# Will this change to a Trainium2 kernel pass its check?

The kernel runs 3 model parts in a row (fnetb, mingru, cerebras) on the 8 cores of one Trainium2 chip. It is written with Tile and Bass and kept as a source tree under src/, which a build step joins into one file. The check builds it, runs it in the instruction-level simulator with the race detector on, and compares the outputs with a reference. The source before the change passes.

## The change

~~~diff
--- a/src/cerebras/mix.py
+++ b/src/cerebras/mix.py
@@ -30,5 +30,7 @@
     wait(c.POOL, c.dve, mixed)
     c.links.gather(c.links.mix, mem["all_mix"][:], mem["mix_t"][:], settle=False, read=c.links.mix_sent)
     wait(c.POOL, *c.links.mix_sent.now)
+    c.links.let_go(c.links.dense, (0,))
+    c.marks["dense"] = c.links.dense, c.links.dense.arrives(1)
     c.holds(c.pool, mem["mix_t"], mem["all_mix"])
 
--- a/src/cerebras/out.py
+++ b/src/cerebras/out.py
@@ -27,6 +27,7 @@
     wait(c.POOL, c.dve, v)
     c.links.gather(c.links.x, mem["all_x"][:], x[:], read=c.links.x_sent)
     c.marks["x sent"] = c.links.x_sent.now
+    c.links.let_go(c.links.dense, range(1, 8))
     c.holds(c.dve, x, mem["x_own"], c.bank[0])
     c.holds(c.pool, x, mem["all_x"])
 
--- a/src/common/exchange.py
+++ b/src/common/exchange.py
@@ -21,6 +21,7 @@
         self.pair, self.shared = ([tick(f"{n}{e}") for e in range(k)] for n, k in (("pair", 5), ("shared", 3)))
         self.ends, self.mix, self.x = (tick(n) for n in ("ends_in", "mix_in", "x_in"))
         self.mix_sent, self.x_sent = tick("mix_sent"), tick("x_sent")
+        self.dense = tick("dense")
         self.shares = tick("shares_in")
         self.rows, self.stats, self.slices = (tick(n) for n in ("rows_in", "stats_in", "slices_in"))
         self.block_sent, self.rows_sent = tick("block_sent"), tick("rows_sent")
@@ -67,8 +68,10 @@
         to = by(arm, rank)
         self.core.POOL.remote_dma(theirs, mine, arrived.sem, self.read.sem, **to)
         return engines(to)
+    def let_go(self, tick, ranks):
+        self.arms(lambda arm, rank: 0, lambda rank: self.core.POOL.nop().then_inc(tick.sem, 1) if rank in ranks else None, settle=False)
     def pass_on(self, tick):
-        self.arms(lambda arm, rank: 0, lambda rank: self.core.POOL.nop().then_inc(tick.sem, 1) if rank < 2 else None, settle=False)
+        self.let_go(tick, (0, 1))
         tick.arrives(1)
         return tick.now
     def fan_out(self, arrived, theirs, mine):
--- a/src/common/ready.py
+++ b/src/common/ready.py
@@ -1,5 +1,4 @@
 from src.common import ring
-from src.common.tick import wait
 def warm(core, n):
     ident, out = core.mem["ident"][:], ring.take(core, 4 + core.keys.n % 4)[:].rearrange("p (f n) -> p f n", f=4)
     for _ in range(n // 4):
@@ -14,14 +13,6 @@
 def spare(core):
     core.dve.by(core.DVE.memset(core.mem["spare"][:], 0.0))
     core.holds(core.dve, core.mem["spare"])
-def enter(core):
-    c, spare, hello = core, core.mem["spare"], core.mem["hello"]
-    c.dve.by(c.DVE.memset(spare[:, 2:3], 0.0))
-    wait(c.POOL, c.pool, c.pool.by(c.POOL.memset(spare[:, 3:4], 0.0)))
-    c.last.by(c.SP.dma_start(out=hello[0:1, 0:8], in_=c.ins["cerebras_b_down"].rearrange("(o d) -> o d", o=1)[:, 0:8]), 16)
-    c.holds(c.dve, spare)
-    c.holds(c.pool, spare)
-    c.holds(c.last, hello)
 def preload(core, function):
     c, spare = core, core.mem["spare"]
     c.act.by(c.ACT.activation(spare[:, 1:2], spare[:, 0:1], function))
--- a/src/plan.py
+++ b/src/plan.py
@@ -32,6 +32,6 @@
     rows += [*gates[1:3], shallow, *gates[3:], *keys(3, 6), *y, *o, *keys(6, 10), *early(0, 2), deep, *keys(10, 15), *gated[:2], ("steps sent",)]
     rows += [*gated[2:], shallow, *keys(15, 18), ("third sum sent",), *keys(18, 24), *gated_down, *early(2, 5), deep, *early(5, 8), shallow]
     rows += [*heads[:3], ("block sent",), *heads[3:4], ("rows sent",), *heads[4:], *later(8, 16)]
-    rows += [*dense[:7], ("x sent",), *dense[7:]]
+    rows += [*dense[:4], ("dense",), *dense[4:6], ("x sent",), *dense[6:]]
     core.stream.list(rows)
 
--- a/src/schedule.py
+++ b/src/schedule.py
@@ -7,7 +7,7 @@
 from src.common.core import Core
 from src.common.flip import flip
 from src.common.held import Late, Places, slots
-from src.common.ready import enter, pad, preload, spare, warm
+from src.common.ready import pad, preload, spare, warm
 from src.common.tick import wait
 from src.fnetb import angles, columns, config as fnetb, down, finish, tables, tokens, up
 from src.mingru import blocks, carry, config as mingru, gates, out, scan, sides, trail, up as gated
@@ -19,19 +19,17 @@
     c.turned, c.keys, c.pairs, c.scanned = [], Keys(c), 0, [0, 0]
     c.parts = [[c.nc.dram_tensor(f"gather{i}{h}", [4, 128, 768], BF) for h in (0, 1)] for i in (0, 1)]
     c.third = c.nc.dram_tensor("gather2", [128, 1536], BF)
-    rows = lambda ap, h, g: ap.rearrange("(g h a b) d -> h a g (b d)", g=4, h=2, b=4)[h, :, g : g + 2]
-    wide = lambda ap, g: ap.rearrange("g (a b) d -> a g (b d)", b=4)[:, g : g + 2]
-    halves = lambda i: [(rows(outs[i][:, :], h, g), wide(part[:, :, :], g)) for h, part in enumerate(c.parts[i]) for g in (0, 2)]
-    with c.section("to the mix"):
+    with c.section("all layers"):
         fnet_layer(c)
         gates_part(c)
         hand_over(c, gated_part(c))
         attention(c)
-    store(c, halves(0))
-    with c.section("dense"):
         dense_part(c)
-    store(c, halves(1))
-    store(c, [(outs[2][:, :], c.third[:, :])])
+    rows = lambda ap, h, g: ap.rearrange("(g h a b) d -> h a g (b d)", g=4, h=2, b=4)[h, :, g : g + 2]
+    wide = lambda ap, g: ap.rearrange("g (a b) d -> a g (b d)", b=4)[:, g : g + 2]
+    stores = [(rows(outs[i][:, :], h, g), wide(part[:, :, :], g)) for i, parts in enumerate(c.parts) for h, part in enumerate(parts) for g in (0, 2)]
+    for some in (stores, [(outs[2][:, :], c.third[:, :])]):
+        store(c, some)
 def store(c, pairs):
     for arm in c.tc.SwitchCoreId([mybir.EngineType.SP], n=128):
         if arm.logical % 8 == 0:
@@ -177,6 +175,7 @@
     preload(c, F.Exp)
     multiplied = scores.multiply(c, q, heads.key(c, ready))
     residual(c)
+    send_rows(c, 1, (0,), mem["rows"])
     scored = scores.cached(c, c.keys, q)
     new = scores.new(c, multiplied)
     c.stream.pump()
@@ -184,17 +183,15 @@
     v = heads.value(c)
     ready = weights.columns(c, d, a)
     mixed = mix.whole(c, ready, spread, v)
+    preload(c, F.Sqrt)
     mix.exchange(c, mixed)
+    c.stream.pump()
+def dense_part(c):
+    output.exchange(c, output.project(c))
+    c.stream.pump()
     c.holds(c.pool, *c.parts[0])
-    c.stream.pump()
-def dense_part(c):
-    enter(c)
-    preload(c, F.Sqrt)
-    output.exchange(c, output.project(c))
-    c.stream.pump()
     a, d = sums.send(c, 4, blocks.product(c, 1, c.gated))
     c.second_read = [(c.act, a), (c.dve, d)]
-    send_rows(c, 1, (0,), c.mem["rows"])
     c.stream.pump()
     warm(c, 16)
     ready = widen.flip(c, widen.normalize(c))
@@ -204,7 +201,7 @@
     send_rows(c, 1, (1,), c.mem["keep"])
     warm(c, 12)
     dense.exchange(c, dense.shares(c, ready))
-    c.holds(c.pool, c.parts[1][1])
+    c.holds(c.pool, *c.parts[1])
     warm(c, 30)
     last.finish(c, dense.total(c), c.third)
 
~~~

## Review

The change merges two sections into one, drops the function enter, adds a tick named dense released by let_go, and moves send_rows and the stores. The old order is a section named to the mix, a store of halves(0), a section named dense with the rest, then the stores of halves(1) and third. This look asks what order the functions ahead of attention issue.

~~~text
$ cat -n src/schedule.py | sed -n '81,160p'
81	def turn_over(c, e, ready, eps, centred, xt, gain, bias=None, keep=None, idle=0, function=None, flips="", padding=0):
82	    pieces = norm.halves(c)
83	    counted = norm.stats(c, pieces, eps, centred, ready, keep, quick=True, between=lambda: c.keys.flip(flips[:1]))
84	    c.keys.flip(flips[1:])
85	    pad(c, padding)
86	    warm(c, idle)
87	    if centred:
88	        d, a = norm.scale(c, pieces, centred, counted)
89	        flipped = flip(c, xt, [(c.dve, d), (c.act, a)], c.mem["rows"], c.mem["ident"], gain, bias)
90	    else:
91	        flipped = flip(c, xt, [(c.dve, norm.diagonal(c, counted)), (c.act, c.kept)], keep, c.mem["diag"], gain)
92	    preload(c, function)
93	    warm(c, 12)
94	    return sums.share(c, e, xt, flipped)
95	def gates_part(c):
96	    mem = c.mem
97	    summed = sums.receive(c, 1)
98	    c.stream.pump()
99	    c.keys.flip("a")
100	    kept = finish.rows(c, summed)
101	    c.keys.flip("aaaaaa")
102	    counted = finish.mean_square(c, kept, mingru.EPS)
103	    c.keys.flip("a")
104	    pad(c, 26)
105	    warm(c, 26)
106	    flipped = flip(c, mem["xt1"], [(c.dve, norm.diagonal(c, counted))], mem["keep"], mem["diag"], mingru.GAIN)
107	    ready = sums.share(c, 1, mem["xt1"], flipped)
108	    send_rows(c, 0, (0, 1), mem["keep"])
109	    c.holds(c.dve, mem["keep"])
110	    c.holds(c.act, mem["keep"])
111	    preload(c, F.Sigmoid)
112	    gates.forget_and_feed(c, mem["xt1"], 0, ready[0])
113	    begun = sides.begin(c, mem["xt1"])
114	    gates.forget_and_feed(c, mem["xt1"], 1, ready[1])
115	    joined = carry.join(c, scan.ends(c))
116	    sided = sides.end(c, mem["xt1"], begun)
117	    carry.exchange(c, joined)
118	    c.stream.pump()
119	    c.late = Late(c.ACT, c.rank_on_act)
120	    prepared = trail.prepare(c, sided)
121	    c.keys.flip("aaaaaadd")
122	    received = carry.receive(c)
123	    c.keys.flip("aaaaaaaa")
124	    counts = trail.trail(c, carry.combine(c, received), prepared)
125	    c.stream.pump()
126	    product = lambda s: out.product(c, s, "go", 6, lambda f: (c.dve, counts[s, f]), "out_bias")
127	    sums.send(c, 2, product(1))
128	    c.marks["third sum sent"] = c.sum_sent
129	    c.stream.pump()
130	    preload(c, F.Sqrt)
131	    product(0)
132	def gated_part(c):
133	    mem = c.mem
134	    c.keys.flip("ada")
135	    summed = sums.receive(c, 2)
136	    c.stream.pump()
137	    wait(c.ACT, *c.rows_sent)
138	    ready = turn_over(c, 2, summed, mingru.EPS, False, mem["xt0"], mingru.MLP_GAIN, keep=mem["keep"], idle=12, function=F.Silu, flips="aa", padding=18)
139	    counts = gated.up(c, mem["xt0"], ready)
140	    preload(c, F.Sqrt)
141	    c.stream.pump()
142	    sums.send(c, 3, blocks.product(c, 0, counts), s=0)
143	    c.marks["block sent"] = c.links.pass_on(c.links.block_sent)
144	    c.stream.pump()
145	    c.keys.flip("adadadadadadada")
146	    return counts
147	def hand_over(c, counts):
148	    summed = sums.receive(c, 3)
149	    rows = c.mem["rows"]
150	    counted = norm.stats(c, norm.halves(c), cerebras.EPS, True, summed, keep=rows, quick=True)
151	    c.gated = counts
152	    wait(c.POOL, *c.links.cast.now)
153	    wait(c.POOL, c.act, c.kept)
154	    c.links.fan_out(c.links.rows, c.mem["row_in"][:], lambda h: rows[64 * h : 64 * h + 64])
155	    wait(c.POOL, *counted[1])
156	    stat = c.mem["stat"][:, 0:4]
157	    c.links.fan_out(c.links.stats, c.mem["stat_in"][:, 0:4], lambda h: stat[64 * h : 64 * h + 64])
158	    c.marks["rows sent"] = c.links.pass_on(c.links.rows_sent)
159	    c.stream.pump()
160	    c.holds(c.pool, *c.names("rows", "row_in", "stat", "stat_in"))
~~~

This look asks how src/common/exchange.py defines ticks, arms, pass_on and gather, and which semaphores each one increments.

~~~text
$ cat -n src/common/exchange.py | sed -n '1,80p'
1	from concourse.libnrt import PhysicalAddress
2	from concourse.replica_groups import get_dma_mask_from_physical, logical_to_physical_core_id
3	from src.common.tick import Tick, wait
4	ARMS = 128
5	def route(arm, rank):
6	    there = PhysicalAddress.from_phys(logical_to_physical_core_id(arm.logical - arm.logical % 8 + rank))
7	    return dict(pid=there.pnc, routing_id=there.rid, dma_engine_mask=get_dma_mask_from_physical(arm.pa.phys, there.phys))
8	def engines(to):
9	    return bin(to["dma_engine_mask"]).count("1")
10	def share_out(arm, rank):
11	    to, narrow = route(arm, rank), min(route(arm, r)["dma_engine_mask"] for r in range(8))
12	    if to["dma_engine_mask"] != narrow:
13	        to["dma_engine_mask"] &= ~narrow
14	    assert engines(to) == 8, to
15	    return to
16	class Links:
17	    def __init__(self, core):
18	        tick = lambda name: Tick(core.tc, name, fresh=True)
19	        self.core = core
20	        self.sent, self.lent, self.cast, self.read = (tick(n) for n in ("sent", "lent", "cast", "read"))
21	        self.pair, self.shared = ([tick(f"{n}{e}") for e in range(k)] for n, k in (("pair", 5), ("shared", 3)))
22	        self.ends, self.mix, self.x = (tick(n) for n in ("ends_in", "mix_in", "x_in"))
23	        self.mix_sent, self.x_sent = tick("mix_sent"), tick("x_sent")
24	        self.shares = tick("shares_in")
25	        self.rows, self.stats, self.slices = (tick(n) for n in ("rows_in", "stats_in", "slices_in"))
26	        self.block_sent, self.rows_sent = tick("block_sent"), tick("rows_sent")
27	        self.hello = tick("hello")
28	        self.root = [[tick(f"root{i}{h}") for h in range(2 if i == 1 else 1)] for i in range(3)]
29	        self.reads = dict.fromkeys(range(8), 0)
30	        self.waited = dict.fromkeys(range(8), 0)
31	    def to_pair(self, arrived, read, theirs, mine):
32	        c = self.core
33	        for arm in c.POOL.switch_core_id(n=ARMS):
34	            c.POOL.remote_dma(theirs, mine, arrived.sem, read.sem, **route(arm, arm.logical % 8 ^ 1))
35	        arrived.arrives(16)
36	        read.arrives(16)
37	        return c.pool.by(c.POOL.nop())
38	    def gather(self, arrived, theirs, mine, settle=True, pattern="R p f -> S p R f", read=None):
39	        c, G, read = self.core, self.core.POOL, read or self.cast
40	        G.remote_dma_broadcast_einops(theirs, mine, arrived.sem, read.sem, repeat=pattern)
41	        read.arrives(G.remote_dma_broadcast_local_sem_inc)
42	        arrived.arrives(16)
43	        if settle:
44	            wait(G, *read.now)
45	        c.pool.by(G.nop())
46	    def deal(self, arrived, theirs, mine):
47	        c, G = self.core, self.core.POOL
48	        G.remote_dma_broadcast_einops(theirs, mine, arrived.sem, self.cast.sem, rearrange="R p (S f) -> S p R f")
49	        self.cast.arrives(G.remote_dma_broadcast_local_sem_inc)
50	        arrived.arrives(16)
51	        wait(G, *self.cast.now)
52	        c.pool.by(G.nop())
53	    def arms(self, send, landed=None, settle=True):
54	        c, after = self.core, dict(self.reads)
55	        for arm in c.POOL.switch_core_id(n=ARMS):
56	            rank = arm.logical % 8
57	            after[rank] = self.reads[rank] + send(arm, rank)
58	            if landed:
59	                if settle and after[rank] > self.waited[rank]:
60	                    c.POOL.wait_ge(self.read.sem, after[rank])
61	                landed(rank)
62	        self.reads = after
63	        if landed and settle:
64	            self.waited = dict(after)
65	        return c.pool.by(c.POOL.nop())
66	    def transfer(self, arm, rank, arrived, theirs, mine, by=route):
67	        to = by(arm, rank)
68	        self.core.POOL.remote_dma(theirs, mine, arrived.sem, self.read.sem, **to)
69	        return engines(to)
70	    def pass_on(self, tick):
71	        self.arms(lambda arm, rank: 0, lambda rank: self.core.POOL.nop().then_inc(tick.sem, 1) if rank < 2 else None, settle=False)
72	        tick.arrives(1)
73	        return tick.now
74	    def fan_out(self, arrived, theirs, mine):
75	        to = lambda rank: range(rank, 8, 2) if rank < 2 else ()
76	        self.arms(lambda arm, rank: sum(self.transfer(arm, r, arrived, theirs, mine(rank), share_out) for r in to(rank)))
77	        arrived.arrives(8)
78	    def swap(self, arrived, theirs, mine):
79	        send = lambda arm, rank: sum(self.transfer(arm, r, arrived, theirs(rank % 2), mine(r)) for r in (rank, rank ^ 1))
80	        return self.arms(send, lambda rank: self.core.POOL.wait_ge(arrived.sem, 32))
~~~

src/schedule.py lines 147 to 160 show rows sent and the holds on rows; exchange.py lines 38 to 45 show gather waiting on its read tick when settle is true, and lines 53 to 65 show arms with settle false leaving reads unwaited. This look asks what order attention and dense_part issue.

~~~text
$ cat -n src/schedule.py | sed -n '161,225p'
161	def residual(c):
162	    x_slice, row_in = c.mem["x_slice"], c.mem["row_in"]
163	    wait(c.POOL, *c.links.rows.now)
164	    c.sliced = c.links.swap(c.links.slices, lambda h: x_slice[64 * h : 64 * h + 64, :], lambda r: row_in[:, 192 * (r % 4) : 192 * (r % 4) + 192])
165	    c.holds(c.pool, row_in, x_slice)
166	def attention(c):
167	    mem = c.mem
168	    c.stream.pump()
169	    c.keys.flip("adad")
170	    assert c.keys.n == BANKS
171	    c.stream.pump()
172	    normalized = intake.normalize(c)
173	    warm(c, 8)
174	    ready = intake.flip(c, normalized)
175	    warm(c, 6)
176	    q = heads.query(c, ready)
177	    preload(c, F.Exp)
178	    multiplied = scores.multiply(c, q, heads.key(c, ready))
179	    residual(c)
180	    scored = scores.cached(c, c.keys, q)
181	    new = scores.new(c, multiplied)
182	    c.stream.pump()
183	    d, a, spread = weights.rows(c, scored, new)
184	    v = heads.value(c)
185	    ready = weights.columns(c, d, a)
186	    mixed = mix.whole(c, ready, spread, v)
187	    mix.exchange(c, mixed)
188	    c.holds(c.pool, *c.parts[0])
189	    c.stream.pump()
190	def dense_part(c):
191	    enter(c)
192	    preload(c, F.Sqrt)
193	    output.exchange(c, output.project(c))
194	    c.stream.pump()
195	    a, d = sums.send(c, 4, blocks.product(c, 1, c.gated))
196	    c.second_read = [(c.act, a), (c.dve, d)]
197	    send_rows(c, 1, (0,), c.mem["rows"])
198	    c.stream.pump()
199	    warm(c, 16)
200	    ready = widen.flip(c, widen.normalize(c))
201	    preload(c, F.Gelu_apprx_tanh)
202	    blocks.second(c)
203	    wait(c.POOL, *c.dve.now)
204	    send_rows(c, 1, (1,), c.mem["keep"])
205	    warm(c, 12)
206	    dense.exchange(c, dense.shares(c, ready))
207	    c.holds(c.pool, c.parts[1][1])
208	    warm(c, 30)
209	    last.finish(c, dense.total(c), c.third)
~~~

The earlier lines of exchange.py stop at swap, so to_root is still unseen. This look asks how to_root sends rows, which read counts it adds, and whether it waits for its local reads or for arrival before it returns.

~~~text
$ cat -n src/common/exchange.py | sed -n '78,140p'
78	    def swap(self, arrived, theirs, mine):
79	        send = lambda arm, rank: sum(self.transfer(arm, r, arrived, theirs(rank % 2), mine(r)) for r in (rank, rank ^ 1))
80	        return self.arms(send, lambda rank: self.core.POOL.wait_ge(arrived.sem, 32))
81	    def to_root(self, arrived, theirs, mine, ranks=range(8)):
82	        G, count = self.core.POOL, 12 * len(ranks)
83	        send = lambda arm, rank: self.transfer(arm, 0, arrived, theirs(rank), mine) if rank in ranks else 0
84	        return self.arms(send, lambda rank: G.wait_ge(arrived.sem, count) if rank == 0 else None)
85	    def greet(self, after):
86	        c, t = self.core, self.core.mem["hello"]
87	        v = c.dve.by(c.DVE.memset(t[:, 0:8], 0.0))
88	        wait(c.POOL, c.dve, v)
89	        wait(c.POOL, *after)
90	        send = lambda arm, rank: self.transfer(arm, rank ^ 1, self.hello, t[:, 8:16], t[:, 0:8])
91	        def landed(rank):
92	            c.POOL.wait_ge(self.hello.sem, 16)
93	            if rank >= 2:
94	                c.POOL.nop().then_inc(self.block_sent.sem, 1)
95	                c.POOL.nop().then_inc(self.rows_sent.sem, 1)
96	        self.arms(send, landed)
97	        c.holds(c.dve, t)
98	        c.holds(c.pool, t)
~~~

This look asks which tables src/plan.py places, and which rows precede the gates named block sent, rows sent and x sent.

~~~text
$ cat -n src/plan.py | sed -n '1,80p'
1	from src.cerebras import config as cerebras_config
2	from src.cerebras import plan as cerebras
3	from src.common import columns, consts, shared
4	from src.common.stream import LITTLE, MUCH
5	from src.common.tick import wait
6	from src.fnetb import config as fnetb_config
7	from src.fnetb import plan as fnetb
8	from src.mingru import config as mingru_config
9	from src.mingru import plan as mingru
10	def place(core):
11	    for table in (consts.PLAN, columns.PLAN, shared.PLAN, fnetb.TENSORS, mingru.TENSORS, cerebras.TENSORS):
12	        core.mem.plan(table)
13	    core.columns.list(core.early, fnetb_config.COLUMNS)
14	    core.columns.list(core.small, mingru_config.COLUMNS + cerebras_config.COLUMNS)
15	    core.columns.list(core.small, cerebras_config.PAIRED, 256)
16	def stream(core):
17	    ins, values = core.ins, core.mem["values"]
18	    keys = lambda first, last: cerebras.keys(ins, first, last)
19	    early = lambda a, b: cerebras.values(ins, values, a, b, "values, first half")
20	    later = lambda a, b: cerebras.values(ins, values, a, b, "values, second half")
21	    first = (("gain_row", "fnetb_g_b0"), ("bias_row", "fnetb_b_b0"), ("down_bias", "fnetb_b_m0down"))
22	    last = (("out_bias", "mingru_b_o"), ("v_bias", "cerebras_b_v"), ("o_bias", "cerebras_b_o"), ("end_bias", "cerebras_b_down"))
23	    early_rows = core.columns.loads(0) + [lambda v=v: consts.put(core, core.early, *v) for v in first]
24	    small = core.columns.loads(1) + core.columns.loads(2) + [lambda v=v: consts.put(core, core.last, *v) for v in last]
25	    tables, up, down, gates, sides = fnetb.tables(ins), fnetb.up(ins), fnetb.down(ins), mingru.gates(ins), mingru.sides(ins)
26	    gated, gated_down, heads, dense = mingru.up(ins), mingru.down(ins), cerebras.heads(ins), cerebras.dense(ins)
27	    first, y, o = [*up, *down, *keys(0, 3), *gates[:1]], sides[:3], sides[3:]
28	    rows = [lambda: wait(core.SP, *core.table[2].now), *tables, *early_rows, *(row for pair in zip(first, small) for row in pair), *first[len(small) :]]
29	    rows.insert(rows.index(down[3]), lambda: core.stream.keep(MUCH))
30	    rows.insert(rows.index(up[3]), ("first sum sent",))
31	    deep, shallow = (lambda: core.stream.keep(MUCH)), (lambda: core.stream.keep(LITTLE))
32	    rows += [*gates[1:3], shallow, *gates[3:], *keys(3, 6), *y, *o, *keys(6, 10), *early(0, 2), deep, *keys(10, 15), *gated[:2], ("steps sent",)]
33	    rows += [*gated[2:], shallow, *keys(15, 18), ("third sum sent",), *keys(18, 24), *gated_down, *early(2, 5), deep, *early(5, 8), shallow]
34	    rows += [*heads[:3], ("block sent",), *heads[3:4], ("rows sent",), *heads[4:], *later(8, 16)]
35	    rows += [*dense[:7], ("x sent",), *dense[7:]]
36	    core.stream.list(rows)
~~~

The new tick is awaited through marks by the stream. src/plan.py line 35 shows x sent standing after dense[:7], and to_root at exchange.py lines 82 to 84 shows the root waiting for 12 per sending rank. This look asks how the stream evaluates a marker row.

~~~text
$ cat -n src/common/stream.py | sed -n '1,80p'
1	import math
2	from src.common.arena import REGION
3	from src.common.tick import Tick, wait, waits
4	UNIT, UNITS, PARTS = 512, REGION["ring"][1] // 512, 9
5	LITTLE, MUCH = 1200e3, 1600e3
6	RUN = 2048
7	PART = 2048
8	def cut(out, source):
9	    shape = out.shape
10	    n, d = (1, shape[1]) if len(shape) == 2 else shape[1:]
11	    run = RUN if 2 * d > RUN else None
12	    if len(shape) == 2:
13	        k = -(-2 * d // PART)
14	        return [(out[:, i * d // k : (i + 1) * d // k], source[:, i * d // k : (i + 1) * d // k], run) for i in range(k)]
15	    if run:
16	        return [(out[:, i, :], source[:, i, :], run) for i in range(n)]
17	    step = -(-n // -(-2 * n * d // PART))
18	    return [(out[:, i : min(i + step, n), :], source[:, i : min(i + step, n), :], None) for i in range(0, n, step)]
19	class Load:
20	    def __init__(self, name, source, shape, units, at):
21	        self.name, self.source, self.shape, self.units, self.at = name, source, shape, units, at
22	        self.tensor, self.landed, self.freed = None, [], None
23	class Stream:
24	    def __init__(self, core):
25	        self.core, self.ticks = core, [Tick(core.tc, f"load{i}") for i in range(PARTS)]
26	        self.rows, self.loads, self.by_name, self.next, self.head, self.issued = [], [], {}, 0, 0, 0
27	        self.flown, self.flying, self.most = [], [], LITTLE
28	        self.placed = {}
29	    def list(self, rows):
30	        for row in rows:
31	            if callable(row) or len(row) != 4:
32	                self.rows.append(row)
33	                continue
34	            name, source, shape, units = row
35	            if self.head % UNITS + units > UNITS:
36	                self.head += UNITS - self.head % UNITS
37	            load = Load(name, source, shape, units, self.head)
38	            self.head += units
39	            self.rows.append(load)
40	            self.loads.append(load)
41	            self.by_name[name] = load
42	    def keep(self, most):
43	        self.most = most
44	    def pump(self):
45	        while self.next < len(self.rows) and self.write(self.rows[self.next]):
46	            self.next += 1
47	    def write(self, row):
48	        c = self.core
49	        if isinstance(row, Load):
50	            return self.ring_load(row)
51	        if callable(row):
52	            row()
53	            return True
54	        if len(row) == 1:
55	            if row[0] in c.marks:
56	                wait(c.SP, *c.marks[row[0]])
57	            return row[0] in c.marks
58	        if row[4] not in c.free:
59	            return False
60	        self.placed[row[0]] = self.fly(row[3], row[1], row[2], c.free[row[4]])
61	        return True
62	    def fly(self, out, source, tensor, free):
63	        c, raised = self.core, []
64	        for to, piece, run in cut(out, source):
65	            tick, size = self.ticks[len(self.flown) % PARTS], 2 * math.prod(to.shape)
66	            while len(self.flying) == PARTS or sum(self.flying) + size > self.most:
67	                wait(c.SP, *self.flown[-len(self.flying)])
68	                self.flying.pop(0)
69	            self.flying.append(size)
70	            waits(c.SP, free)
71	            self.flown.append((tick, tick.by(c.SP.dma_start(out=to, in_=piece, max_dma_last_dim=run), 16)))
72	            raised.append(self.flown[-1])
73	            c.holds(tick, tensor)
74	        return raised
75	    def ring_load(self, load):
76	        c, i = self.core, self.issued
77	        over = [x for x in self.loads[:i] if x.at < load.at + load.units - UNITS and x.at + x.units > load.at - UNITS]
78	        if any(x.freed is None for x in over):
79	            return False
80	        load.tensor = c.mem.place(load.name, "ring", load.at % UNITS * UNIT, load.shape)
~~~

This look asks what a section opens and closes in Tile and what holds and names do.

~~~text
$ cat -n src/common/core.py | sed -n '1,80p'
1	from src.common.arena import Arena
2	from src.common.columns import Columns
3	from src.common.exchange import Links
4	from src.common.stream import Stream
5	from src.common.tick import Tick
6	class Core:
7	    def __init__(self, tc, ins, outs):
8	        self.tc, self.nc, self.ins, self.outs = tc, tc.nc, ins, outs
9	        nc = tc.nc
10	        self.PE, self.ACT, self.DVE, self.POOL, self.SP = nc.tensor, nc.scalar, nc.vector, nc.gpsimd, nc.sync
11	        self.pe, self.act, self.dve, self.pool = (Tick(tc, n) for n in ("pe", "act", "dve", "pool"))
12	        self.first, self.early, self.small, self.last = (Tick(tc, n) for n in ("first", "early", "small", "last"))
13	        self.table = [Tick(tc, f"table{i}") for i in range(7)]
14	        self.mem = Arena(nc)
15	        self.bank = self.mem.banks
16	        self.columns = Columns(self)
17	        self.stream = Stream(self)
18	        self.links = Links(self)
19	        self.listed = [self.pe, self.act, self.dve, self.pool, self.first, self.early, self.small, self.last]
20	        self.listed += self.table + self.stream.ticks
21	        self.together = [self.first, self.early, self.small, self.last, *self.table]
22	        self.free = {}
23	        self.marks = {}
24	        self.evacuated = [[] for _ in range(8)]
25	        self.kept = 0
26	        self.held = {}
27	    def section(self, name):
28	        return Section(self, name)
29	    def holds(self, tick, *tensors):
30	        assert tick.n > tick.base, tick.name
31	        self.held.update({(id(t), tick.name): (tick, tick.n, t) for t in tensors})
32	    def names(self, *names):
33	        return [self.mem[n] for n in names]
34	class Section:
35	    def __init__(self, core, name):
36	        self.core, self.name = core, name
37	    def __enter__(self):
38	        c = self.core
39	        for t in c.listed:
40	            t.base, t.seen = t.n, {}
41	        self.done, c.held = {}, {}
42	        self.ctx = c.tc.tile_critical(name=self.name, done=self.done)
43	        return self.ctx.__enter__()
44	    def __exit__(self, *error):
45	        c = self.core
46	        for tick, n, t in c.held.values():
47	            n = tick.n if tick in c.together else n
48	            self.done.setdefault((tick.sem, n - tick.base), []).append(t[:])
49	        for t in c.listed:
50	            if t.n > t.base:
51	                self.done.setdefault((t.sem, t.n - t.base), [])
52	        return self.ctx.__exit__(*error)
~~~

The diff for src/cerebras/out.py and mix.py showed the new releases; their surroundings are unseen. This look asks which waits stand before the x gather in out.py, and what the project function reads.

~~~text
$ cat -n src/cerebras/out.py | sed -n '1,50p'
1	from src.common.arena import BF
2	from src.common.ready import warm
3	from src.common.tick import wait
4	def project(core):
5	    c, mem, out = core, core.mem, core.bank[0][:, 0:192]
6	    w = c.stream.use("co")
7	    wait(c.PE, c.pool, c.sliced)
8	    c.PE.matmul(out, lhsT=mem["ident"][:], rhs=mem["x_slice"][:], start=True, stop=False)
9	    c.PE.matmul(out, lhsT=mem["ones"][:], rhs=mem["o_bias"][:], start=False, stop=False)
10	    warm(c, 40)
11	    wait(c.PE, *c.links.mix.now)
12	    for head in range(12):
13	        g, i = divmod(head, 3)
14	        lhsT = mem["all_mix"][:, 2 * g : 2 * g + 2, :].rearrange("p r (b h) -> p h (r b)", h=3)[:, i]
15	        ins = c.PE.matmul(out, lhsT=lhsT, rhs=w[:, head, :], start=False, stop=head == 11)
16	    v = c.pe.by(ins)
17	    c.stream.free("co")
18	    c.holds(c.pe, *c.names("ident", "x_slice", "ones", "o_bias", "all_mix"), c.bank[0])
19	    return v
20	def exchange(core, summed):
21	    c, mem, x = core, core.mem, core.mem["x_sent"]
22	    out = c.bank[0][:, 0:192]
23	    wait(c.DVE, c.pe, summed)
24	    c.DVE.tensor_copy(x[:, 0:96].bitcast(BF), out)
25	    v = c.dve.by(c.DVE.bn_stats(x[:, 96:102], out))
26	    c.dve.by(c.DVE.tensor_copy(mem["x_own"][:], out))
27	    wait(c.POOL, c.dve, v)
28	    c.links.gather(c.links.x, mem["all_x"][:], x[:], read=c.links.x_sent)
29	    c.marks["x sent"] = c.links.x_sent.now
30	    c.holds(c.dve, x, mem["x_own"], c.bank[0])
31	    c.holds(c.pool, x, mem["all_x"])
~~~

The diff puts core 0's release after the wait on mix_sent in mix.py. This look asks what mix.whole and mix.exchange read and write before that, and which tiles they hold.

~~~text
$ cat -n src/cerebras/mix.py | sed -n '1,50p'
1	from src.common.tick import wait, waits
2	def new(core, spread, valued):
3	    c, mem = core, core.mem
4	    wait(c.PE, c.dve, spread)
5	    wait(c.PE, c.act, valued)
6	    for i in range(3):
7	        to = c.bank[1][:, 0:192].rearrange("p (b h) -> p h b", h=3)[:, i]
8	        ins = c.PE.matmul(to, lhsT=mem["new_v"][:, 128 * i : 128 * i + 128], rhs=mem["spread"][:, i, :], start=False, stop=i == 2, skip_group_check=True)
9	    return ins
10	def whole(core, ready, spread, valued):
11	    c, mem, out = core, core.mem, core.bank[1]
12	    order = [(i, half) for half in (0, 1) for i in (0, 1, 2)] + [(i, half) for i in range(3, 16) for half in (0, 1)]
13	    for i, half in order:
14	        wait(c.PE, c.dve, ready[half])
15	        waits(c.PE, c.stream.placed[f"value{i}"])
16	        for q in range(3 * i, 3 * i + 3):
17	            for s in (2 * half, 2 * half + 1):
18	                lhsT, rhs = mem["values"][:, q, 128 * s : 128 * s + 128], mem["weights_t"][:, s, 4 * q : 4 * q + 4]
19	                c.PE.matmul(out[:, 4 * q : 4 * q + 4], lhsT=lhsT, rhs=rhs, start=q == s == 0, stop=False, skip_group_check=True)
20	    ins = new(c, spread, valued)
21	    wait(c.DVE, c.pe, c.pe.by(ins))
22	    v = c.dve.by(c.DVE.tensor_copy(mem["mix_t"][:], out[:, 0:192]))
23	    c.holds(c.pe, *c.names("new_v", "spread", "values", "weights_t"), out)
24	    c.holds(c.dve, mem["mix_t"], out)
25	    return v
26	def exchange(core, mixed):
27	    c, mem = core, core.mem
28	    waits(c.POOL, [c.links.sent.now, c.links.lent.now])
29	    wait(c.POOL, *c.links.ends.now)
30	    wait(c.POOL, c.dve, mixed)
31	    c.links.gather(c.links.mix, mem["all_mix"][:], mem["mix_t"][:], settle=False, read=c.links.mix_sent)
32	    wait(c.POOL, *c.links.mix_sent.now)
33	    c.holds(c.pool, mem["mix_t"], mem["all_mix"])
~~~

The lines read show Section rebasing the listed ticks at line 40 of core.py. This look asks what sums.send does for exchange 4.

~~~text
$ cat -n src/common/sums.py | sed -n '1,70p'
1	from src.common.tick import wait
2	def product(core, s, terms):
3	    c, counts = core, []
4	    for h in (0, 1):
5	        for i, (lhsT, rhs, ready) in enumerate(terms):
6	            if ready:
7	                wait(c.PE, *ready)
8	            ins = c.PE.matmul(c.bank[2 * s + h][:, 0:384], lhsT=lhsT, rhs=rhs(h), start=i == 0, stop=i == len(terms) - 1)
9	        counts.append(c.pe.by(ins))
10	    c.holds(c.pe, c.bank[2 * s], c.bank[2 * s + 1])
11	    return counts
12	def copy(core, s, out, counts):
13	    c = core
14	    wait(c.ACT, c.pe, counts[0])
15	    a = c.act.by(c.ACT.copy(out[:, 0:384], c.bank[2 * s][:, 0:384]))
16	    wait(c.DVE, c.pe, counts[1])
17	    d = c.dve.by(c.DVE.tensor_copy(out[:, 384:768], c.bank[2 * s + 1][:, 0:384]))
18	    c.holds(c.act, out, c.bank[2 * s])
19	    c.holds(c.dve, out, c.bank[2 * s + 1])
20	    return a, d
21	def send(core, e, counts, s=1):
22	    c, out, into = core, core.mem["send"], core.mem[f"recv{e}"]
23	    for eng in (c.ACT, c.DVE):
24	        wait(eng, *c.links.sent.now)
25	    a, d = copy(c, s, out, counts)
26	    wait(c.POOL, c.act, a)
27	    wait(c.POOL, c.dve, d)
28	    c.sum_sent = c.pool, c.links.to_pair(c.links.pair[e], c.links.sent, into[:], out[:])
29	    c.holds(c.pool, into, out)
30	    return a, d
31	def receive(core, e):
32	    c, counts, came = core, [], core.mem[f"recv{e}"]
33	    wait(c.PE, *c.links.pair[e].now)
34	    for h in (0, 1):
35	        ins = c.PE.matmul(c.bank[h][:, 0:384], lhsT=c.mem["ident"][:], rhs=came[:, 384 * h : 384 * h + 384], start=False, stop=True, skip_group_check=True)
36	        counts.append((c.pe, c.pe.by(ins)))
37	    c.holds(c.pe, came, c.mem["ident"], c.bank[0], c.bank[1])
38	    return counts
39	def share(core, e, xt, ready):
40	    c = core
41	    for tick, n in ready:
42	        wait(c.POOL, tick, n)
43	    c.links.to_pair(c.links.shared[e], c.links.lent, xt[:, 1], xt[:, 0])
44	    c.holds(c.pool, xt)
45	    return [ready, [c.links.shared[e].now]]
~~~

This look asks which cerebras tiles lie at which offsets, in particular x_sent, x_own, all_x, mix_t and all_mix, and the dense weight sizes.

~~~text
$ cat -n src/cerebras/plan.py | sed -n '1,60p'
1	from src.common.arena import BF, F32
2	TENSORS = {
3	    "v_bias": ("const", 5440, (1, 384), BF), "o_bias": ("const", 6208, (1, 192), BF), "ones32": ("const", 6592, (128, 1), F32),
4	    "quarter": ("const", 6624, (128, 192), BF),
5	    "flipped_keys": ("keys", 0, (128, 192, 128), BF), "values": ("values", 0, (128, 48, 512), BF),
6	    "row_in": ("act", 16896, (64, 768), BF), "rows_in": ("act", 23040, (64, 768), BF), "stat_in": ("act", 39584, (64, 8), F32),
7	    "all_mix": ("act", 26112, (128, 8, 192), BF),
8	    "all_x": ("act", 18432, (128, 8, 102), F32), "x_sent": ("act", 29600, (128, 102), F32), "h_t": ("act", 3072, (128, 12, 64), BF), "q_t": ("act", 4608, (128, 192), BF),
9	    "k_t": ("act", 4992, (128, 192), BF), "qk": ("act", 5376, (128, 192), F32), "new_v": ("act", 36608, (64, 384), BF),
10	    "spread": ("act", 37376, (64, 3, 64), BF), "scores": ("act", 0, (128, 192), F32), "weights": ("act", 768, (64, 384), BF),
11	    "fourfold": ("act", 23040, (64, 3, 4, 128), BF), "weights_t": ("act", 34656, (128, 4, 192), BF), "mix_t": ("act", 36192, (128, 192), BF),
12	    "x_own": ("act", 37760, (128, 192), F32), "end_bias": ("act", 30368, (1, 192), BF),
13	    "x_slice": ("act", 30752, (128, 192), BF), "peak": ("act", 31136, (64, 16), F32), "y_own": ("act", 31200, (128, 192), BF),
14	    "wide_rows": ("act", 31584, (128, 1536), BF), "h2_t": ("act", 0, (128, 12, 128), BF), "hidden3": ("act", 3072, (128, 6, 128), BF),
15	    "shares": ("act", 6144, (128, 1536), BF), "came": ("act", 26112, (128, 8, 192), BF),
16	}
17	def by_pairs(source, n):
18	    return source.rearrange("b h s e -> (b h s e)").rearrange("(q p x) -> p q x", p=128, x=128 * n)
19	def keys(ins, first, last):
20	    source = by_pairs(ins["cerebras_k_past"], 8)
21	    return [(f"key{i}", source[:, i, :], (128, 1024), 4) for i in range(first, last)]
22	def values(ins, tensor, first, last, key):
23	    source = by_pairs(ins["cerebras_v_past"], 4)
24	    return [(f"value{i}", source[:, 3 * i : 3 * i + 3, :], tensor, tensor[:, 3 * i : 3 * i + 3, :], key) for i in range(first, last)]
25	def heads(ins):
26	    twos = lambda name: ins[name].rearrange("(k u p c) d -> k p u (c d)", p=128, u=2, c=2)
27	    return [(f"c{n}{k}", twos(f"cerebras_w_{n}")[k], (128, 2, 768), 6) for n in "qkv" for k in range(3)]
28	def chunk(loads, j):
29	    return loads[j // 4][:, j // 2 % 2, 384 * (j % 2) : 384 * (j % 2) + 384]
30	def dense(ins):
31	    up = ins["cerebras_w_up"].rearrange("(k c p) d -> k p c d", p=128, c=2)
32	    down = ins["cerebras_w_down"]
33	    rows = [("co", ins["cerebras_w_o"].rearrange("(c p) d -> p c d", p=128), (128, 12, 192), 9)]
34	    return rows + [(f"cu{k}", up[k], (128, 2, 768), 6) for k in range(6)] + [(f"cd{k}", down[128 * k : 128 * k + 128, :], (128, 1536), 6) for k in range(6)]
~~~

Offsets of shared tiles such as recv1 to recv3 decide the overlaps with all_x. This look asks what src/common/shared.py lists for the act region.

~~~text
$ cat -n src/common/shared.py | sed -n '1,20p'
1	from src.common.arena import BF, F32
2	PLAN = {
3	    "xt0": ("act", 0, (128, 2, 6, 128), BF), "xt1": ("act", 3072, (128, 2, 6, 128), BF), "hidden": ("act", 6144, (128, 12, 256), BF),
4	    "send": ("act", 12288, (128, 768), BF), "rows": ("act", 13824, (128, 768), BF), "keep": ("act", 15360, (128, 768), BF),
5	    **{f"recv{e}": ("act", 16896 + 1536 * e, (128, 768), BF) for e in range(4)},
6	    "stat": ("act", 39424, (128, 8), F32), "raw": ("act", 39456, (128, 12), F32), "spare": ("act", 39520, (128, 8), F32),
7	    "recv4": ("act", 34656, (128, 768), BF), "own": ("act", 38528, (128, 2, 128), BF),
8	    "square_sums": ("act", 39552, (128, 2), F32), "diag": ("act", 13824, (128, 128), BF),
9	}
~~~

This hands in the forecast and asks whether the check agrees.

## Verdict

1. The change merges two sections, removes enter, sends rows earlier, delays stores of parts[0], and adds the tick dense.
2. Before, the boundary rebased ticks (core.py 39-40) and ordered reuse; now explicit waits must.
3. Tiles: recv4 (34656) shares weights_t; the pair writes it after its PE met the mix arrivals (out.py 11), and this core's gather follows mix.whole. all_x (18432) overlaps recv1 to recv3, whose reads likely precede that gather too.
4. Rows: POOL waits for c.kept (schedule.py 153) and to_root waits for local reads and, on rank 0, arrivals.
5. dense: exchange.py let_go gives each core one increment, core 0 after mix_sent, the others after the settled x gather. SP waits for 1. The weight co stands ahead of that wait in the list, so project and the gather need nothing behind it.
6. Still open: intake.py and stream.py past line 80 were not read, and the supply of fresh semaphores was not shown. The SP wait weighs most and likely resolves.

Forecast: passes.

## The check

~~~text
tile_stack_fnetb_mingru_cerebras.py: 52 modules, 1854 lines
Relative error of output 0 in the simulator: 3.646e-03
Relative error of output 1 in the simulator: 6.632e-03
Relative error of output 2 in the simulator: 7.654e-03
1 passed
~~~

## What the pass rests on

The check passed, with relative errors of 3.646e-03, 6.632e-03 and 7.654e-03 on the three outputs, which agrees with the answer handed in. Does the kernel stop when the mark precedes co?

The row order in src/plan.py puts the weight co, the first of dense[:4], ahead of the mark dense. On cores 1 to 7 SP waits at that mark until POOL releases dense after the settled x gather in src/cerebras/out.py, and that gather needs project, whose matmuls read co. With the mark ahead of co, SP on those cores should wait for POOL, POOL for DVE, DVE for PE and PE for the load of co that SP has not started, so the run should stop in a deadlock.

~~~diff
--- a/src/plan.py
+++ b/src/plan.py
@@ -32,6 +32,6 @@
     rows += [*gates[1:3], shallow, *gates[3:], *keys(3, 6), *y, *o, *keys(6, 10), *early(0, 2), deep, *keys(10, 15), *gated[:2], ("steps sent",)]
     rows += [*gated[2:], shallow, *keys(15, 18), ("third sum sent",), *keys(18, 24), *gated_down, *early(2, 5), deep, *early(5, 8), shallow]
     rows += [*heads[:3], ("block sent",), *heads[3:4], ("rows sent",), *heads[4:], *later(8, 16)]
-    rows += [*dense[:4], ("dense",), *dense[4:6], ("x sent",), *dense[6:]]
+    rows += [("dense",), *dense[:6], ("x sent",), *dense[6:]]
     core.stream.list(rows)
 
~~~

Deadlock in the simulator run, with a message naming semaphores: SP on cores 1 to 7 waits on dense, while PE there waits on a load semaphore for co. The build itself likely succeeds.

~~~text
tile_stack_fnetb_mingru_cerebras.py: 52 modules, 1854 lines
E   concourse.bass_interp.DeadlockException: Deadlock detected!
Core 0 deadlocked waiting for Sem139 (x_in), sem=2 is_ge 16 in I-8545: ACT EventSemaphore wait:S[x_in]>=16  layer=timed_kernel
Core 0 deadlocked waiting for Sem139 (x_in), sem=2 is_ge 16 in I-8543: DVE BNStatsAggregate wait:S[x_in]>=16 out=[dt.float32@timed_kernel/stat_113_set:[[8, 128], [1, 2]]] in=[dt.float32@timed_kernel/all_x_159_set+96:[[816, 128], [102, 8], [1, 6]]]  update:S[dve]++1 layer=timed_kernel
Core 0 deadlocked waiting for Sem103 (dve), sem=151 is_ge 164 in I-8593:  PL SwitchCoreId wait:S[dve]>=164 bodies=['__switch_core_id_8592_b0', '__switch_core_id_8592_b1', '__switch_core_id_8592_b2', '__switch_core_id_8592_b3', '__switch_core_id_8592_b4', '__switch_core_id_8592_b5', '__switch_core_id_8592_b6', '__switch_core_id_8592_b7', '__switch_core_id_8592_b8', '__switch_core_id_8592_b9', '__switch_core_id_8592_b10', '__switch_core_id_8592_b11', '__switch_core_id_8592_b12', '_
Core 0 deadlocked waiting for Sem103 (dve), sem=151 is_ge 155 in I-8557:  PE Matmult wait:S[dve]>=155 out=[dt.float32@bank0_set:[[512, 128], [1, 128]]] in=[dt.bfloat16@timed_kernel/ident_95_set:[[128, 128], [1, 128]], dt.bfloat16@timed_kernel/wide_rows_177_set:[[1536, 128], [1, 128]]] start_tensor_calc=True stop_tensor_calc=True tile_size=(128, 128) tile_position=(0, 0)  layer=timed_kernel
Core 0 deadlocked waiting for Sem104 (pool), sem=21 is_ge 23 in I-11726:  SP EventSemaphore wait:S[pool]>=23  layer=timed_kernel
(cores stuck: [0, 1, 2, 3, 4, 5, 6, 7]; every core's waits and its program are in check.log)
1 failed
~~~

## Why

In src/plan.py the weight co, the first row of dense[:4], stands ahead of the mark dense, where SP waits. On cores 1 to 7 the let_go call in src/cerebras/out.py raises dense after the x gather, and that gather sends what project computed with co; so SP there has to issue co's load before that wait. With the mark moved ahead of co, the run deadlocked with all eight cores stuck, and core 0 had x_in at 2 where 16 was needed. The printed message does not show the waits of cores 1 to 7, and the runs do not isolate the merged section or the earlier send_rows.

In these runs, the kernel passed with co listed ahead of the SP wait that, on cores 1 to 7, ends after the x gather, and stopped with co listed behind it.

Read before the verdict: src/schedule.py:81-160, src/common/exchange.py:1-80, src/schedule.py:161-225, src/common/exchange.py:78-140, src/plan.py:1-80, src/common/stream.py:1-80, src/common/core.py:1-80, src/cerebras/out.py:1-50, src/cerebras/mix.py:1-50, src/common/sums.py:1-70, src/cerebras/plan.py:1-60, src/common/shared.py:1-20.
